# Will this change to a Trainium2 kernel pass its check?

The kernel runs 3 model parts in a row (opt350, modernb, gemma1b) on the 8 cores of one Trainium2 chip. It is written with Tile and Bass and kept as a source tree under src/, which a build step joins into one file. The check builds it, runs it in the instruction-level simulator with the race detector on, and compares the outputs with a reference. The source before the change passes.

## The change

~~~diff
--- a/src/common/arena.py
+++ b/src/common/arena.py
@@ -10,8 +10,8 @@
     "mid": (BASE + 40 * K, 16 * K),
     "eastmid": (BASE + 10 * K, 46 * K),
     "up": (BASE + 56 * K, 32 * K),
-    "down": (BASE + 88 * K, 33536),
-    "west": (BASE + 88 * K + 33536, 83 * K - 33536),
+    "down": (BASE + 88 * K, 27 * K),
+    "west": (BASE + 115 * K, 56 * K),
     "act": (BASE + 171 * K, 36 * K),
 }
 class Arena:
--- a/src/gemma1b/layer.py
+++ b/src/gemma1b/layer.py
@@ -15,7 +15,6 @@
 Gelu = mybir.ActivationFunctionType.Gelu_apprx_tanh
 def begin(cx, g):
     plan.load_gain(cx, g)
-    cx.pool.tick(cx.pool.eng.memset(g.pad, 0.0))
     g.shared = shares(cx, g)
 def keys(cx, g, s, after):
     g.staged[s] = cx.stream.load(*plan.cache(cx, "k", s, g.kst[s][:]), after=after)
@@ -30,6 +29,7 @@
     modernb_plan.load(cx, m, 3, [sent])
     values(cx, g, 1, [t.wo_free])
     g.w.update(cx.stream.run(plan.projections(cx, g, ("wv",)), after=[t.up_free], who=ZERO))
+    plan.mlp_load(cx, g, "wgate", [t.down_free], OTHERS, 0, WITH_MODERNB)
 def clear(cx, g, t):
     cache.clear_values(cx, g, [t.wo_free])
 def attention_weights(cx, g, m, t, sent):
@@ -37,9 +37,13 @@
     g.w.update(cx.stream.run(plan.projections(cx, g, ("wk", "wq")), after=[t.down_free], who=ZERO))
     values(cx, g, 0, g.keys_turned)
     g.w["wo"] = cx.stream.load(*plan.rows(cx, "w_o", g.wo[:]), after=[m.kv_used])
+    plan.mlp_load(cx, g, "wgate", [], OTHERS, WITH_MODERNB)
+WITH_MODERNB = 2
+AHEAD = 5
 def mlp_weights(cx, g, m):
-    for name, after in (("wgate", m.up_free), ("wup", m.up_free), ("wdown", m.picked)):
-        plan.mlp_load(cx, g, name, [after], OTHERS)
+    for who in (ZERO, OTHERS):
+        plan.mlp_load(cx, g, "wup", [m.up_free], who)
+    plan.mlp_load(cx, g, "wdown", [m.picked], OTHERS, 0, AHEAD)
 def small(cx, g):
     cache.clear_new(cx, g)
     g.weighted = factor_weights(cx, g)
@@ -48,7 +52,7 @@
     with section(cx, "gemma1b_tokens"):
         projected = project_tokens(cx, g, g.w, m.y1T, [m.picked])
         marks = heads(cx, g, m.y1T, projected)
-        for name in ("wgate", "wup", "wdown"):
+        for name in ("wgate", "wdown"):
             plan.mlp_load(cx, g, name, [marks[0]], ZERO)
 def attention(cx, g):
     with section(cx, "gemma1b_attention"):
@@ -63,7 +67,7 @@
         shifted = att.peak(cx, g, duo, full)
         mix = att.weigh(cx, g, r, duo, shifted, [value, *g.values])
         load_table(cx, Gelu)
-        project(cx, g, g.w, [mix])
+        plan.mlp_load(cx, g, "wdown", [project(cx, g, g.w, [mix])], OTHERS, AHEAD, 8)
         choose(cx, g)
         warm(cx, 12, cx.ring.peek(cx.pe))
 def feed(cx, g):
--- a/src/gemma1b/plan.py
+++ b/src/gemma1b/plan.py
@@ -10,9 +10,8 @@
     t.kT = m.place("g_kT", "east", 0, [128, OWN, 2, BLK, 128])
     t.kst = [m.place(f"g_kst{s}", "eastmid", 17408 + 8704 * s, [128, BLK, E]) for s in range(OWN)]
     t.v = m.place("g_v", "eastmid", 26112, [128, OWN, BLK + 1, E])
-    mlp = lambda lo: cx.down[:, lo:lo + KT * HID].rearrange("p (j c) -> p j c", j=KT)
-    t.wgate, t.wup = mlp(0), mlp(KT * HID)
-    t.pad = cx.down[:, 13824:2 * KT * HID]
+    mlp = lambda tile: tile[:, 0:KT * HID].rearrange("p (j c) -> p j c", j=KT)
+    t.wgate, t.wup = mlp(cx.up), mlp(cx.down)
     t.wdown = cx.low[0:HALF, 0:8 * D].rearrange("p (a n) -> p a n", a=8)
     view = lambda lo, n: cx.up[:, lo:lo + KT * n].rearrange("p (j c) -> p j c", j=KT)
     t.wk, t.wv, t.wq = view(0, E), view(KT * E, E), view(2 * KT * E, 1024)
@@ -98,18 +97,17 @@
         src = cx.ins["gemma1b_g_m2"][q * OUT4:(q + 1) * OUT4].unsqueeze(0).to_broadcast([32, OUT4])
         cx.sp.eng.dma_start(out=t.gain4[32 * q:32 * q + 32, :], in_=src).then_inc(cx.gain_sem, 16)
     t.gain_in = (cx.gain_sem, 64)
-def mlp_load(cx, t, name, after, who):
+def mlp_load(cx, t, name, after, who, lo=0, hi=9):
     tile, src = getattr(t, name), cx.ins[f"gemma1b_w_{name[1:]}"]
     first, n = (FF - ZERO_HID, ZERO_HID) if who == ZERO else ((cx.sp.pid + 6) % 7 * HID, HID)
     if name != "wdown":
-        w = src[:, bass.ds(first, n)].rearrange("(a p) n -> p a n", p=128)
-        parts = [(tile[:, :, 0:n], w)]
+        parts = [(tile[:, lo:hi, 0:n], src[:, bass.ds(first, n)].rearrange("(a p) n -> p a n", p=128)[:, lo:hi, :])]
     else:
         full = n // HALF
-        parts = [(tile[:, 0:full, :], src[bass.ds(first, full * HALF), :].rearrange("(a p) n -> p a n", p=HALF))]
-        if n % HALF:
-            rest = src[first + full * HALF:first + n, :].unsqueeze(1)
-            parts.append((tile[0:n % HALF, full:full + 1, :], rest))
+        w = src[bass.ds(first, full * HALF), :].rearrange("(a p) n -> p a n", p=HALF)
+        parts = [(tile[:, lo:min(hi, full), :], w[:, lo:min(hi, full), :])]
+        if n % HALF and hi > full:
+            parts.append((tile[0:n % HALF, full:full + 1, :], src[first + full * HALF:first + n, :].unsqueeze(1)))
     for dst, w in parts:
         t.w[name] = t.w.get(name, []) + cx.stream.load(dst, w, after, who)
 
--- a/src/modernb/plan.py
+++ b/src/modernb/plan.py
@@ -8,7 +8,7 @@
     t.wv = m.place("m_wv", "west", 9216, [128, KT, D])
     t.wq = m.place("m_wq", "west", 18432, [128, KT, D])
     view = lambda tile, lo, tiles, n: tile[:, lo:lo + tiles * n].rearrange("p (j c) -> p j c", j=tiles)
-    cx.down = m.place("down", "down", 0, [128, 16704])
+    cx.down = m.place("down", "down", 0, [128, 2 * KT * FF])
     cx.low = m.place("low", "west", 27648, [128, (KT + HT) * D])
     t.wo, t.wdown = view(cx.low, 0, KT, D), view(cx.low, KT * D, HT, D)
     t.wgate, t.wup = view(cx.down, 0, KT, FF), view(cx.down, KT * FF, KT, FF)
--- a/src/opt350/layer.py
+++ b/src/opt350/layer.py
@@ -51,7 +51,7 @@
     with section(cx, "opt350_up_own", cx.sp, by_lanes=[t.hidT]):
         cx.pe.see(*t.x1)
         t.hid_own = hidden_own(cx, t, t.w)
-        loads(t.hid_own[-1])
+        loads(t.hid_own[3])
 def peers(cx, t, idle):
     with section(cx, "opt350_peers", by_lanes=[t.hidT]):
         idle()
--- a/src/opt350/project.py
+++ b/src/opt350/project.py
@@ -17,7 +17,8 @@
     for n in (0, 1):
         cut = slice(n * 512, (n + 1) * 512)
         last = pe.eng.matmul(acc[0:OWN, cut], lhsT=cx.ident[0:OWN, 0:OWN], rhs=t.xown[:, cut], start=False, stop=False)
-    return pe.tick(last)
+        mark = mark if n else pe.tick(last)
+    return mark
 def out_projection(cx, t, w, acc):
     pe = cx.pe
     pe.see(w["wo"])
~~~

## Review

The diff moves wgate to cx.up and wup to the start of cx.down, removes the memset of g.pad, and spreads the OTHERS loads: wgate just above clear and in attention_weights, wup and part of wdown in mlp_weights, the rest of wdown in attention. This first look opens src/gemma1b/layer.py to find where each hunk stands and which waits each load carries.

~~~text
$ cat -n src/gemma1b/layer.py | sed -n '1,80p'
1	from concourse import mybir
2	from src.common.section import section
3	from src.common.ahead import load_table, warm
4	from src.common.stream import OTHERS, ZERO
5	from src.gemma1b import attention as att
6	from src.gemma1b import cache, plan
7	from src.gemma1b.finish import finish, residual
8	from src.gemma1b.heads import heads, new_value
9	from src.gemma1b.heads import project as project_tokens
10	from src.gemma1b.heads import weights as factor_weights
11	from src.gemma1b.mlp import choose, down, hidden, shares
12	from src.gemma1b.project import project
13	from src.modernb import plan as modernb_plan
14	Exp = mybir.ActivationFunctionType.Exp
15	Gelu = mybir.ActivationFunctionType.Gelu_apprx_tanh
16	def begin(cx, g):
17	    plan.load_gain(cx, g)
18	    cx.pool.tick(cx.pool.eng.memset(g.pad, 0.0))
19	    g.shared = shares(cx, g)
20	def keys(cx, g, s, after):
21	    g.staged[s] = cx.stream.load(*plan.cache(cx, "k", s, g.kst[s][:]), after=after)
22	def values(cx, g, s, after=()):
23	    g.values += cx.stream.load(*plan.cache(cx, "v", s, g.v[:, s, 0:17, :]), after=after)
24	def turn_waiting(cx, g):
25	    cache.turn_keys(cx, g, cx.dve)
26	def turn_norming(cx, g):
27	    for _ in range(4):
28	        cache.turn_keys(cx, g, cx.act, cx.act)
29	def key_weights(cx, g, m, t, sent):
30	    modernb_plan.load(cx, m, 3, [sent])
31	    values(cx, g, 1, [t.wo_free])
32	    g.w.update(cx.stream.run(plan.projections(cx, g, ("wv",)), after=[t.up_free], who=ZERO))
33	def clear(cx, g, t):
34	    cache.clear_values(cx, g, [t.wo_free])
35	def attention_weights(cx, g, m, t, sent):
36	    modernb_plan.load(cx, m, 4, [sent])
37	    g.w.update(cx.stream.run(plan.projections(cx, g, ("wk", "wq")), after=[t.down_free], who=ZERO))
38	    values(cx, g, 0, g.keys_turned)
39	    g.w["wo"] = cx.stream.load(*plan.rows(cx, "w_o", g.wo[:]), after=[m.kv_used])
40	def mlp_weights(cx, g, m):
41	    for name, after in (("wgate", m.up_free), ("wup", m.up_free), ("wdown", m.picked)):
42	        plan.mlp_load(cx, g, name, [after], OTHERS)
43	def small(cx, g):
44	    cache.clear_new(cx, g)
45	    g.weighted = factor_weights(cx, g)
46	    cache.gains(cx, g)
47	def tokens(cx, g, m):
48	    with section(cx, "gemma1b_tokens"):
49	        projected = project_tokens(cx, g, g.w, m.y1T, [m.picked])
50	        marks = heads(cx, g, m.y1T, projected)
51	        for name in ("wgate", "wup", "wdown"):
52	            plan.mlp_load(cx, g, name, [marks[0]], ZERO)
53	def attention(cx, g):
54	    with section(cx, "gemma1b_attention"):
55	        load_table(cx, Exp)
56	        q = g.got[:, 0:16].rearrange("p (f h c) -> p f h c", f=2, h=4)
57	        k, v = (g.got[:, at:at + 4].rearrange("p (f c) -> p f c", f=2) for at in (16, 20))
58	        x = g.got[:, 24:36].rearrange("p (j c) -> p j c", j=6)
59	        cx.dve.tick(cx.dve.eng.tensor_copy(g.x[:, 0:6, :], x))
60	        cx.dve.tick(cx.dve.eng.tensor_copy(g.x[:, 6:9, :], x[:, 0:3, :]))
61	        r, duo, full = att.scores(cx, g, q, k, g.keys_turned)
62	        value = new_value(cx, g, v, [])
63	        shifted = att.peak(cx, g, duo, full)
64	        mix = att.weigh(cx, g, r, duo, shifted, [value, *g.values])
65	        load_table(cx, Gelu)
66	        project(cx, g, g.w, [mix])
67	        choose(cx, g)
68	        warm(cx, 12, cx.ring.peek(cx.pe))
69	def feed(cx, g):
70	    with section(cx, "gemma1b_mlp"):
71	        down(cx, g, g.w, [hidden(cx, g, g.w)])
72	        cx.sp.see(g.w["wdown"])
73	def last(cx, g):
74	    with section(cx, "gemma1b_residual"):
75	        rest = residual(cx, g)
76	    with section(cx, "gemma1b_finish"):
77	        finish(cx, g, rest)
~~~

Layer.py shows tokens (47-52) loading the ZERO weights after marks[0], and attention_weights (35-39) with ZERO projections. WITH_MODERNB=2 means wgate tiles 0-1 after t.down_free and 2-8 with an empty after list. The plan hunk leads here: where do wk, wv, wq, wo, wdown and the other tiles lie, and how long are they?

~~~text
$ cat -n src/gemma1b/plan.py | sed -n '1,80p'
1	from types import SimpleNamespace
2	from concourse import bass
3	from src.common.arena import F32
4	from src.common.stream import ZERO
5	from src.gemma1b.config import BLK, D, E, FF, HALF, HID, HID4, KT, OUT4, OWN, TOK, ZERO_HID
6	SMALL = 4608
7	def place(cx):
8	    m = cx.mem
9	    t = SimpleNamespace(w={}, turned_keys=0, keys_turned=[], staged={}, values=[])
10	    t.kT = m.place("g_kT", "east", 0, [128, OWN, 2, BLK, 128])
11	    t.kst = [m.place(f"g_kst{s}", "eastmid", 17408 + 8704 * s, [128, BLK, E]) for s in range(OWN)]
12	    t.v = m.place("g_v", "eastmid", 26112, [128, OWN, BLK + 1, E])
13	    mlp = lambda lo: cx.down[:, lo:lo + KT * HID].rearrange("p (j c) -> p j c", j=KT)
14	    t.wgate, t.wup = mlp(0), mlp(KT * HID)
15	    t.pad = cx.down[:, 13824:2 * KT * HID]
16	    t.wdown = cx.low[0:HALF, 0:8 * D].rearrange("p (a n) -> p a n", a=8)
17	    view = lambda lo, n: cx.up[:, lo:lo + KT * n].rearrange("p (j c) -> p j c", j=KT)
18	    t.wk, t.wv, t.wq = view(0, E), view(KT * E, E), view(2 * KT * E, 1024)
19	    t.wo = m.place("g_wo", "west", 0, [128, 8, D])
20	    t.mine = m.place("g_mine", "west", 50688, [HALF, 2, 4, 32])
21	    t.some = m.place("g_some", "west", 51200, [128, 8], F32)
22	    t.other = m.place("g_other", "west", 51232, [128, 1], F32)
23	    t.gain4 = m.place("g_gain4", "const", 2432, [128, OUT4])
24	    at = SMALL
25	    def small(name, shape, dtype=F32):
26	        nonlocal at
27	        size = (4 if dtype is F32 else 2)
28	        for n in shape[1:]:
29	            size *= n
30	        out = m.place(f"g_{name}", "act", at, shape, dtype)
31	        at += -(-size // 32) * 32
32	        return out
33	    bf = cx.ones.dtype
34	    t.pack = small("pack", [128, 8, 36], bf)
35	    t.got = small("got", [128, 36], bf)
36	    t.xq = small("xq", [128, KT, TOK], bf)
37	    t.xsq = small("xsq", [128, KT, TOK])
38	    t.xsum = small("xsum", [128, TOK])
39	    t.xsum6 = small("xsum6", [128, 6, TOK])
40	    t.part6 = small("part6", [128, 6, TOK])
41	    t.parts6 = small("parts6", [96, 3])
42	    t.ms6 = small("ms6", [96, 1])
43	    t.rstd6 = small("rstd6", [96, 1])
44	    t.diag6 = small("diag6", [96, 96])
45	    t.sq6 = small("sq6", [128, 6, 2, TOK])
46	    t.gain = small("gain", [128, 4, KT])
47	    t.gqk = small("gqk", [128, 5, 2])
48	    t.tail = small("tail", [1, 128], bf)
49	    t.x = small("x", [128, KT, OWN])
50	    t.xg1 = small("xg1", [128, KT, OWN])
51	    t.sq = small("sq", [128, KT, OWN])
52	    t.part2 = small("part2", [128, OWN], bf)
53	    t.ms2 = small("ms2", [128, OWN])
54	    t.rstd2 = small("rstd2", [128, OWN])
55	    t.vraw = small("vraw", [128, 2, TOK])
56	    t.qk = small("qk", [128, 5, 2, TOK])
57	    t.turn = small("turn", [128, 5, 2, TOK])
58	    t.turned = small("turned", [128, 5, 2, TOK])
59	    t.peak = small("peak", [128, 8])
60	    t.top = small("top", [8, 1])
61	    t.tops = small("tops", [8, OWN, BLK + 1, 4])
62	    t.pT = small("pT", [128, OWN, BLK + 1, 4], bf)
63	    t.sums = small("sums", [128, 8])
64	    t.rsum = small("rsum", [128, 8])
65	    t.mixT = small("mixT", [128, 8, OWN], bf)
66	    t.y = small("y", [128, KT, OWN])
67	    t.x2 = small("x2", [128, KT, OWN])
68	    t.x2all = small("x2all", [128, 8, KT, OWN])
69	    t.sq2 = small("sq2", [128, 8, KT, OWN])
70	    t.xg = small("xg", [128, KT, 32], bf)
71	    t.part4 = small("part4", [128, 32])
72	    t.high = small("high", [128, KT, 32], bf)
73	    t.low = small("low", [128, KT, 32], bf)
74	    t.ms4 = small("ms4", [128, 1])
75	    t.rstd4 = small("rstd4", [128, 1])
76	    t.sumsq = small("sumsq", [128, 1])
77	    t.gelu = small("gelu", [128, HID4], bf)
78	    t.hid = small("hid", [128, HID4], bf)
79	    t.hidT = small("hidT", [HALF, 2, 128], bf)
80	    t.part_out = small("part_out", [128, OUT4], bf)
~~~

Plan.py places wk, wv and wq in cx.up at columns 0 to 2 * KT * E + KT * 1024, and the new wgate starts at column 0 of the same tile. Which lines in all of src/ read or write the marks and tiles of the change: up_free, down_free, cx.up, cx.down, cx.low, wgate, wup, picked, hid_own, pad?

~~~text
$ grep -rnE 'up_free|down_free|wo_free|cx\.(up|down|low)\b|"wgate"|\.picked|hid_own|g\.pad|marks\[|ZERO_HID =|HID =|mlp_weights|attention_weights' src
src/opt350/config.py:6:HID = FF // 4
src/opt350/layer.py:42:        t.wo_free = marks[-1]
src/opt350/layer.py:53:        t.hid_own = hidden_own(cx, t, t.w)
src/opt350/layer.py:54:        loads(t.hid_own[-1])
src/opt350/layer.py:60:        t.up_free = cx.pe.last()
src/opt350/layer.py:68:        early, t.down_free = down(cx, t, t.w, acc, t.hid_own)
src/opt350/project.py:15:    add_row(cx, t, acc, 0, [w["rows0"], cx.marks["ones"]])
src/opt350/plan.py:14:    cx.up = m.place("up", "up", 0, [128, 16 * K])
src/opt350/plan.py:15:    t.wup = cx.up[:, 0:8 * K].rearrange("p (j c) -> p j c", j=KT)
src/opt350/plan.py:16:    t.wdown = cx.up[:, 8 * K:16 * K].rearrange("p (j c) -> p j c", j=HT)
src/opt350/attention.py:14:    cx.marks["vcols"] = turn_vectors(cx, t.vec, cx.side.duo, 0, N_FIRST)
src/opt350/attention.py:15:    cx.side.credit = [cx.marks["vcols"]]
src/opt350/ffn.py:25:    ring.give(r, marks[3], marks[7])
src/opt350/ffn.py:45:                        ring.give(r, *marks[-2:])
src/opt350/qkv.py:12:        pe.see(t.loaded[f"x{b}"], cx.marks["ident"])
src/opt350/qkv.py:33:        lane.see(pe.tick(last), cx.marks["vcols"])
src/gemma1b/config.py:6:HID = 928
src/gemma1b/config.py:7:ZERO_HID = FF - 7 * HID
src/gemma1b/layer.py:18:    cx.pool.tick(cx.pool.eng.memset(g.pad, 0.0))
src/gemma1b/layer.py:31:    values(cx, g, 1, [t.wo_free])
src/gemma1b/layer.py:32:    g.w.update(cx.stream.run(plan.projections(cx, g, ("wv",)), after=[t.up_free], who=ZERO))
src/gemma1b/layer.py:34:    cache.clear_values(cx, g, [t.wo_free])
src/gemma1b/layer.py:35:def attention_weights(cx, g, m, t, sent):
src/gemma1b/layer.py:37:    g.w.update(cx.stream.run(plan.projections(cx, g, ("wk", "wq")), after=[t.down_free], who=ZERO))
src/gemma1b/layer.py:40:def mlp_weights(cx, g, m):
src/gemma1b/layer.py:41:    for name, after in (("wgate", m.up_free), ("wup", m.up_free), ("wdown", m.picked)):
src/gemma1b/layer.py:49:        projected = project_tokens(cx, g, g.w, m.y1T, [m.picked])
src/gemma1b/layer.py:51:        for name in ("wgate", "wup", "wdown"):
src/gemma1b/layer.py:52:            plan.mlp_load(cx, g, name, [marks[0]], ZERO)
src/gemma1b/mlp.py:42:    for b, name in ((0, "wgate"), (1, "wup")):
src/gemma1b/plan.py:13:    mlp = lambda lo: cx.down[:, lo:lo + KT * HID].rearrange("p (j c) -> p j c", j=KT)
src/gemma1b/plan.py:15:    t.pad = cx.down[:, 13824:2 * KT * HID]
src/gemma1b/plan.py:16:    t.wdown = cx.low[0:HALF, 0:8 * D].rearrange("p (a n) -> p a n", a=8)
src/gemma1b/plan.py:17:    view = lambda lo, n: cx.up[:, lo:lo + KT * n].rearrange("p (j c) -> p j c", j=KT)
src/modernb/layer.py:24:        cx.marks["vcols"] = turn_vectors(cx, cx.later_vec, cx.side.take(cx.pe), N_FIRST, N_ROWS)
src/modernb/layer.py:25:        cx.side.credit = [cx.marks["vcols"]]
src/modernb/layer.py:71:        m.up_free = cx.pe.last()
src/modernb/layer.py:72:        m.picked = mlp.down(cx, m, m.w, acc, hid)
src/modernb/mlp.py:16:        for b, name in ((0, "wgate"), (1, "wup")):
src/modernb/mlp.py:41:    cx.act.see(t.picked)
(58 lines in all)
~~~

How do projections, rows and mlp_load in the remaining lines of src/gemma1b/plan.py choose their sources, widths and waits?

~~~text
$ cat -n src/gemma1b/plan.py | sed -n '81,116p'
81	    t.parts = small("parts", [128, D], bf)
82	    t.sum8 = small("sum8", [128, 32], bf)
83	    t.sum4 = small("sum4", [128, 32])
84	    t.squares = small("squares", [128, OUT4], bf)
85	    t.yg = small("yg", [128, OUT4])
86	    t.y2 = small("y2", [128, OUT4], bf)
87	    assert at <= 26176, at
88	    m.expose(t.pack, t.got, t.x2, t.x2all, t.part_out, t.parts, t.y2)
89	    return t
90	def cache(cx, name, s, tile):
91	    return (tile, cx.ins[f"gemma1b_{name}_past"][s, 0, :, :].rearrange("(p b) e -> p b e", b=BLK))
92	def rows(cx, name, tile):
93	    return (tile, cx.ins[f"gemma1b_{name}"][:, :].rearrange("(j p) n -> p j n", p=128))
94	def projections(cx, t, names):
95	    return {n: rows(cx, f"w_{n[1:]}", getattr(t, n)[:]) for n in names}
96	def load_gain(cx, t):
97	    for q in range(4):
98	        src = cx.ins["gemma1b_g_m2"][q * OUT4:(q + 1) * OUT4].unsqueeze(0).to_broadcast([32, OUT4])
99	        cx.sp.eng.dma_start(out=t.gain4[32 * q:32 * q + 32, :], in_=src).then_inc(cx.gain_sem, 16)
100	    t.gain_in = (cx.gain_sem, 64)
101	def mlp_load(cx, t, name, after, who):
102	    tile, src = getattr(t, name), cx.ins[f"gemma1b_w_{name[1:]}"]
103	    first, n = (FF - ZERO_HID, ZERO_HID) if who == ZERO else ((cx.sp.pid + 6) % 7 * HID, HID)
104	    if name != "wdown":
105	        w = src[:, bass.ds(first, n)].rearrange("(a p) n -> p a n", p=128)
106	        parts = [(tile[:, :, 0:n], w)]
107	    else:
108	        full = n // HALF
109	        parts = [(tile[:, 0:full, :], src[bass.ds(first, full * HALF), :].rearrange("(a p) n -> p a n", p=HALF))]
110	        if n % HALF:
111	            rest = src[first + full * HALF:first + n, :].unsqueeze(1)
112	            parts.append((tile[0:n % HALF, full:full + 1, :], rest))
113	    for dst, w in parts:
114	        t.w[name] = t.w.get(name, []) + cx.stream.load(dst, w, after, who)
~~~

The grep showed m.up_free set at src/modernb/layer.py:71 and t.down_free at src/opt350/layer.py:68, and plan.py lines 101-114 showed that mlp_load passes who and after to stream.load. Since key_weights now uses t.down_free, where are these loading functions called, and in what order?

~~~text
$ grep -rnE 'key_weights|attention_weights|mlp_weights|gemma\w*\.(begin|tokens|attention|keys|clear|small|feed|last)|down_free|up_free|loads\(' src
src/opt350/layer.py:14:    t.loaded = cx.stream.run(plan.qkv_loads(cx, t))
src/opt350/layer.py:16:    t.w = cx.stream.run({**plan.small_loads(cx, t), **plan.out_load(cx, t)})
src/opt350/layer.py:19:    t.w.update(cx.stream.run({**plan.up_loads(cx, t, 0, 2), **plan.down_loads(cx, t, 0)}))
src/opt350/layer.py:54:        loads(t.hid_own[-1])
src/opt350/layer.py:60:        t.up_free = cx.pe.last()
src/opt350/layer.py:68:        early, t.down_free = down(cx, t, t.w, acc, t.hid_own)
src/opt350/layer.py:69:        loads(early)
src/opt350/plan.py:47:def qkv_loads(cx, t):
src/opt350/plan.py:53:def small_loads(cx, t):
src/opt350/plan.py:66:def up_loads(cx, t, lo, hi):
src/opt350/plan.py:69:def down_loads(cx, t, c):
src/gemma1b/layer.py:29:def key_weights(cx, g, m, t, sent):
src/gemma1b/layer.py:32:    g.w.update(cx.stream.run(plan.projections(cx, g, ("wv",)), after=[t.up_free], who=ZERO))
src/gemma1b/layer.py:35:def attention_weights(cx, g, m, t, sent):
src/gemma1b/layer.py:37:    g.w.update(cx.stream.run(plan.projections(cx, g, ("wk", "wq")), after=[t.down_free], who=ZERO))
src/gemma1b/layer.py:40:def mlp_weights(cx, g, m):
src/gemma1b/layer.py:41:    for name, after in (("wgate", m.up_free), ("wup", m.up_free), ("wdown", m.picked)):
src/modernb/layer.py:26:        loads(mark)
src/modernb/layer.py:43:        loads(m.q_used)
src/modernb/layer.py:71:        m.up_free = cx.pe.last()
src/modernb/layer.py:73:        loads()
src/schedule.py:35:            gemma.begin(cx, g)
src/schedule.py:43:            t.w.update(cx.stream.run(opt_plan.down_loads(cx, t, 1), [sent])), modernb.weights(cx, m, 1, [])))
src/schedule.py:47:        opt.up_own(cx, t, lambda sent: (gemma.keys(cx, g, 0, [sent, t.east_free]), gemma.keys(cx, g, 1, [t.wo_free]),
src/schedule.py:49:        opt.peers(cx, t, lambda: gemma.clear(cx, g, t))
src/schedule.py:58:        opt.down_own(cx, t, lambda sent: gemma.key_weights(cx, g, m, t, sent), lambda: gemma.turn_waiting(cx, g),
src/schedule.py:61:    modernb.queries(cx, m, lambda sent: gemma.attention_weights(cx, g, m, t, sent))
src/schedule.py:68:        modernb.feed(cx, m, acc, lambda: gemma.small(cx, g), lambda: gemma.mlp_weights(cx, g, m))
src/schedule.py:70:        gemma.tokens(cx, g, m)
src/schedule.py:72:    gemma.attention(cx, g)
src/schedule.py:79:        gemma.feed(cx, g)
src/schedule.py:82:    gemma.last(cx, g)
~~~

The lines of plan.py left open how stream.load treats after and who. Layer.py imports OTHERS and ZERO from src/common/stream.py: which queue and which semaphore does each load take, and does a wait for one worker also stand in the stream of the other workers?

~~~text
$ cat -n src/common/stream.py | sed -n '1,80p'
1	RING = 16
2	FULL = (7 << 18, 1 << 18)
3	START = (6 << 18, 1 << 19)
4	RUN = 8192
5	ZERO, OTHERS = ("zero",), ("others",)
6	ALL = ZERO + OTHERS
7	def cuts(n, parts):
8	    at = [n * i // parts for i in range(parts + 1)]
9	    return list(zip(at, at[1:]))
10	class Stream:
11	    def __init__(self, tc, lane):
12	        self.lane = lane
13	        self.ring = [tc.alloc_semaphore(f"stream{i}") for i in range(RING)]
14	        self.used = [()] * RING
15	        self.count = 0
16	        self.flying = []
17	        self.limit, self.size = START
18	    def load(self, dst, src, after=(), who=ALL):
19	        self.lane.see(*after)
20	        if dst.shape[0] > 16 and dst.shape[0] % 16:
21	            even = dst.shape[0] - dst.shape[0] % 16
22	            return [mark for cut in (slice(0, even), slice(even, dst.shape[0])) for mark in self.load(dst[cut], src[cut], (), who)]
23	        if len(dst.shape) == 2:
24	            return [self.piece(dst, src, 2 * dst.shape[0] * dst.shape[1], who)]
25	        rows, tiles, width = dst.shape
26	        marks = []
27	        for left, right in cuts(width, -(-2 * width // RUN)):
28	            size = 2 * rows * tiles * (right - left)
29	            for lo, hi in cuts(tiles, min(-(-size // self.size), tiles)):
30	                piece = (dst[:, lo:hi, left:right], src[:, lo:hi, left:right])
31	                marks.append(self.piece(*piece, size * (hi - lo) // tiles, who))
32	        return marks
33	    def piece(self, dst, src, size, who=ALL):
34	        turn, slot = divmod(self.count, RING)
35	        sem = self.ring[slot]
36	        self.lane.see(*self.used[slot])
37	        self.flying = [x for x in self.flying if x[0] not in self.used[slot]]
38	        while any(sum(n for _, n, cores in self.flying if core in cores) + size > self.limit for core in who):
39	            mark = next(mark for mark, _, cores in self.flying if set(cores) & set(who))
40	            self.lane.see(mark)
41	            self.flying = [x for x in self.flying if x[0] != mark]
42	        cond = None if who == ALL else self.lane.pid == 0 if who == ZERO else self.lane.pid != 0
43	        self.lane.eng.dma_start(out=dst, in_=src, cond=cond, max_dma_last_dim=RUN).then_inc(sem, 16)
44	        self.count += 1
45	        mark = (sem, 16 * (turn + 1))
46	        self.used[slot] = (mark,)
47	        self.flying.append((mark, size, who))
48	        return mark
49	    def run(self, loads, after=(), who=ALL):
50	        return {name: self.load(dst, src, after, who) for name, (dst, src) in loads.items()}
~~~

Stream.py lines 18-48 showed one lane that sees the after marks itself for every core, while who conditions the DMA and picks which flying loads count against the limit. The grep placed marks and project_tokens in src/gemma1b/layer.py:49-52, imported from heads.py. Does marks[0] cover every read of cx.up by the projections, and do cores other than 0 run those reads?

~~~text
$ cat -n src/gemma1b/heads.py | sed -n '1,75p'
1	from concourse import mybir
2	from src.common.consts import column
3	from src.common.matmul import standing
4	from src.gemma1b.config import BLK, D, E, EPS, OWN, TOK
5	ALU = mybir.AluOpType
6	X = mybir.AxisListType.X
7	Square = mybir.ActivationFunctionType.Square
8	N = 6 * TOK
9	def weights(cx, t):
10	    pool = cx.pool
11	    for i, (v, qk) in enumerate(((0.0, 1.0 / E), (1.0 / D, EPS / D), (EPS, EPS * EPS))):
12	        pool.do(pool.eng.memset(t.parts6[0:N, i:i + 1], qk))
13	        pool.do(pool.eng.memset(t.parts6[0:TOK, i:i + 1], v))
14	    return pool.last()
15	def project(cx, t, w, y1T, ready):
16	    pe, dve, ring = cx.pe, cx.dve, cx.ring
17	    dve.see(t.weighted, *ready)
18	    gain = lambda lo, hi: t.gain[:, 0, lo:hi].unsqueeze(2).to_broadcast([128, hi - lo, TOK])
19	    dve.tick(dve.eng.tensor_tensor(t.xq[:, 0:6, :], y1T[:], gain(0, 6), ALU.mult))
20	    pe.see(dve.tick(dve.eng.tensor_tensor(t.xq[:, 6:9, :], y1T[:, 0:3, :], gain(6, 9), ALU.mult)))
21	    r, duo = ring.take(pe)
22	    col = 0
23	    for name, tiles in (("wv", 2), ("wq", 8), ("wk", 2)):
24	        pe.see(w[name])
25	        full = standing(cx, duo[:, col:], getattr(t, name), t.xq, tiles, TOK)
26	        col += tiles * TOK
27	    dve.tick(dve.eng.tensor_tensor(t.xsq[:, 0:6, :], y1T[:], y1T[:], ALU.mult))
28	    dve.do(dve.eng.tensor_tensor(t.xsq[:, 6:9, :], y1T[:, 0:3, :], y1T[:, 0:3, :], ALU.mult))
29	    dve.do(dve.eng.tensor_reduce(t.xsum[:], t.xsq[:].rearrange("p j c -> p c j"), X, ALU.add))
30	    summed = dve.tick(dve.eng.tensor_copy(t.xsum6[:], t.xsum[:].unsqueeze(1).to_broadcast([128, 6, TOK])))
31	    return r, duo, full, summed
32	def heads(cx, t, y1T, projected):
33	    pe, act, dve, pool, ring = cx.pe, cx.act, cx.dve, cx.pool, cx.ring
34	    r, duo, full, summed = projected
35	    raw = duo[:, 0:2 * N].rearrange("p (h f c) -> p h f c", h=6, f=2)
36	    act.see(full)
37	    squared = act.tick(act.eng.activation(t.sq6[:], raw, Square))
38	    by_core = lambda x: x.rearrange("p a (r c) -> p a r c", r=8)
39	    x = t.pack[:, :, 24:36].rearrange("p r (j c) -> p j r c", j=6)
40	    read = act.tick(act.eng.copy(t.vraw[:], raw[:, 0]))
41	    copied = act.tick(act.eng.copy(x, by_core(y1T[:])))
42	    s, cells = ring.take(pe)
43	    pe.see(summed)
44	    dve.see(pe.tick(pe.eng.matmul(cells[0:N, 0:1], lhsT=t.xsum6[:].rearrange("p h c -> p (h c)"), rhs=cx.ones32[:, 0:1],
45	                                  start=True, stop=True)))
46	    dve.tick(dve.eng.tensor_scalar(t.ms6[:], cells[0:N, 0:1], t.parts6[0:N, 1:2], t.parts6[0:N, 2:3], op0=ALU.mult, op1=ALU.add))
47	    dve.see(squared)
48	    part = dve.tick(dve.eng.tensor_reduce(t.part6[:], t.sq6[:].rearrange("p h f c -> p h c f"), X, ALU.add))
49	    dve.see(read)
50	    qk = raw[:, 1:6]
51	    gain = t.gqk[:].unsqueeze(3).to_broadcast([128, 5, 2, TOK])
52	    dve.do(dve.eng.tensor_tensor(t.qk[:], qk, gain, ALU.mult))
53	    pe.see(part)
54	    sums = pe.tick(pe.eng.matmul(cells[0:N, 512:513], lhsT=t.part6[:].rearrange("p h c -> p (h c)"), rhs=cx.ones32[:, 0:1],
55	                                 start=True, stop=True))
56	    dve.see(sums)
57	    pool.see(dve.tick(dve.eng.tensor_scalar(t.ms6[:], cells[0:N, 512:513], t.parts6[0:N, 0:1], t.ms6[:], op0=ALU.mult, op1=ALU.add)))
58	    factor = pool.tick(pool.eng.tensor_tensor(t.rstd6[:], t.ms6[:], cx.mhalf[0:N, 0:1], ALU.pow))
59	    dve.do(dve.eng.tensor_scalar_mul(t.turn[:], t.qk[:], column(cx, "gemma1b_sin")))
60	    cos = column(cx, "gemma1b_cos")
61	    dve.tick(dve.eng.scalar_tensor_tensor(t.turned[:, :, 0, :], t.qk[:, :, 0, :], cos, t.turn[:, :, 1, :],
62	                                          op0=ALU.mult, op1=ALU.subtract))
63	    dve.tick(dve.eng.scalar_tensor_tensor(t.turned[:, :, 1, :], t.qk[:, :, 1, :], cos, t.turn[:, :, 0, :],
64	                                          op0=ALU.mult, op1=ALU.add))
65	    dve.see(factor)
66	    pe.see(dve.tick(dve.eng.tensor_scalar_mul(t.diag6[:], cx.ident32[0:N, 0:N], t.rstd6[:, 0:1])))
67	    dve.see(pe.tick(pe.eng.matmul(cells[:, 0:N], lhsT=cx.ones32[0:N, :], rhs=t.diag6[:], start=True, stop=True)))
68	    wide = by_core(cells[:, 0:N].rearrange("p (h c) -> p h c", h=6))
69	    for f in (0, 1):
70	        out = t.pack[:, :, 8 * f:8 * f + 8].rearrange("p r (h c) -> p h r c", h=4)
71	        dve.tick(dve.eng.tensor_tensor(out, by_core(t.turned[:, 0:4, f, :]), wide[:, 1:5], ALU.mult))
72	    last = []
73	    dve.see(copied)
74	    for at, src, h in ((16, t.turned[:, 4, :, :], 5), (20, t.vraw, 0)):
75	        out = t.pack[:, :, at:at + 4].rearrange("p r (f c) -> p f r c", f=2)
~~~

The grep gave src/schedule.py:35-82 as the callers of key_weights, attention_weights, mlp_weights and tokens. Under which conditions per core and in what order do these callers stand?

~~~text
$ cat -n src/schedule.py | sed -n '24,84p'
24	    place_consts(cx)
25	    t, m, g = opt_plan.place(cx), modernb_plan.place(cx), gemma_plan.place(cx)
26	    y0_in, y0_slots = gathered(cx, "y0_in", 96, 1024)
27	    y1_in, y1_slots = gathered(cx, "y1_in", 48, 768)
28	    acc = cx.duos[3]
29	    flat = lambda x: x[:, :, :].rearrange("p a c -> p (a c)")
30	    with exchange.alltoall(cx, t.heads[:], t.mixT[:], "R p (S c) -> S p R c") as heads:
31	        with section(cx, "opt350_heads"):
32	            opt.begin(cx, t, lambda: modernb.tables(cx, m))
33	            modernb.begin(cx, m)
34	            build_consts32(cx)
35	            gemma.begin(cx, g)
36	            opt.heads(cx, t)
37	        heads.send()
38	        heads.finish()
39	    tokens = [[flat(t.x1P[:, d, 4 * h:4 * h + 4, :]) for d in range(3)] for h in (0, 1)]
40	    sums = [[flat(x) for x in half] for half in t.part_in]
41	    with exchange.four(cx, tokens[0] + tokens[1] + sums[0] + sums[1], 2) as peers:
42	        modernb.constants(cx, m, lambda: opt.open_project(cx, t), lambda spare: opt.spread_gains(cx, t, spare), lambda sent: (
43	            t.w.update(cx.stream.run(opt_plan.down_loads(cx, t, 1), [sent])), modernb.weights(cx, m, 1, [])))
44	        opt.project(cx, t)
45	        for h in (0, 1):
46	            peers.send(tokens[h], [flat(t.x1T[:, 4 * h:4 * h + 4, :])] * 3)
47	        opt.up_own(cx, t, lambda sent: (gemma.keys(cx, g, 0, [sent, t.east_free]), gemma.keys(cx, g, 1, [t.wo_free]),
48	                                        modernb.weights(cx, m, 2, [])))
49	        opt.peers(cx, t, lambda: gemma.clear(cx, g, t))
50	        peers.send(sums[0], [flat(x) for x in t.part_out[0]])
51	        opt.peers_rest(cx, t)
52	        peers.send(sums[1], [flat(x) for x in t.part_out[1]])
53	        modernb.slots(cx, m)
54	    pieces = lambda x: [flat(x[:, 6 * h:6 * h + 6, :]) for h in (0, 1)]
55	    links = {-2: ([flat(m.kv[0])], [flat(m.last)]), -1: (pieces(m.kv[1]), pieces(m.mine)),
56	             1: (pieces(m.kv[2]), pieces(m.mine)), 2: ([flat(m.kv[3])], [flat(m.first)])}
57	    with exchange.neighbours(cx, links):
58	        opt.down_own(cx, t, lambda sent: gemma.key_weights(cx, g, m, t, sent), lambda: gemma.turn_waiting(cx, g),
59	                     lambda: gemma.turn_norming(cx, g))
60	        modernb.keys(cx, m, t.y0, t.y0_marks, lambda: opt.rest(cx, t))
61	    modernb.queries(cx, m, lambda sent: gemma.attention_weights(cx, g, m, t, sent))
62	    with exchange.long(cx, [y0_slots, y1_slots]) as rows:
63	        modernb.windows(cx, m, acc)
64	        rows.send(0, t.y0[:])
65	    modernb.attention(cx, m, acc)
66	    with exchange.gather(cx, g.x2all[:].rearrange("p r j c -> p r (j c)"), g.x2[:].rearrange("p j c -> p (j c)"),
67	                         "R p c -> S p R c") as x2:
68	        modernb.feed(cx, m, acc, lambda: gemma.small(cx, g), lambda: gemma.mlp_weights(cx, g, m))
69	    with exchange.from_zero(cx, g.got[:], [g.pack[:, r, :] for r in range(8)]):
70	        gemma.tokens(cx, g, m)
71	    modernb.out(cx, m, acc)
72	    gemma.attention(cx, g)
73	    x2.send()
74	    rows.send(1, m.y1[:])
75	    x2.finish()
76	    quarter = [slice(288 * q, 288 * q + 288) for q in range(4)]
77	    with exchange.to_zero(cx, [[g.parts[16 * r:16 * r + 16, cut] for cut in quarter] for r in range(1, 8)],
78	                          [g.part_out[32 * q:32 * q + 16, :] for q in range(4)], rows):
79	        gemma.feed(cx, g)
80	    store(cx, outs[0], t.y0, y0_in, 96)
81	    store(cx, outs[1], m.y1, y1_in, 48)
82	    gemma.last(cx, g)
83	    for q, cut in enumerate(quarter):
84	        (nc.sync, nc.scalar)[q % 2].dma_start(out=outs[2][:, cut], in_=g.y2[32 * q:32 * q + 16, :])
~~~

The diff lets loads in src/opt350/layer.py wait on hid_own[3] and the grep showed down_free at line 68. When does key_weights run against the assignment of t.down_free, and what does t.up_free cover?

~~~text
$ cat -n src/opt350/layer.py | sed -n '20,80p'
20	    build_consts(cx)
21	    t.masks = build_masks(cx, t)
22	    t.w["xown"] = plan.load_own(cx, t)
23	    t.vec = load_vectors(cx, cx.act, FIRST_VECTORS)
24	    dve = cx.dve
25	    dve.tick(dve.eng.memset(t.shift[:], 0.0))
26	    t.ones = dve.tick(dve.eng.memset(t.v[:, :, :, 64:65], 1.0))
27	def heads(cx, t):
28	    attention(cx, t)
29	def open_project(cx, t):
30	    t.open = cx.ring.take(cx.pe)
31	    mark = open_projection(cx, t, t.w, t.open[1])
32	    warm(cx, 5, cx.ring.peek(cx.pe))
33	    return mark
34	def spread_gains(cx, t, spare):
35	    warm(cx, 2, cx.ring.take(cx.pe, spare)[1])
36	    spread_rows(cx, t)
37	    warm(cx, 4, cx.duos[spare])
38	def project(cx, t):
39	    with section(cx, "opt350_project"):
40	        r, acc = t.open
41	        marks = out_projection(cx, t, t.w, acc)
42	        t.wo_free = marks[-1]
43	        warm(cx, 9, cx.side.take(cx.pe))
44	        open_down(cx, t, cx.side.duo, t.w)
45	        s, duo = cx.ring.take(cx.pe)
46	        t.x1 = first_norm(cx, t, acc, marks, duo)
47	        warm(cx, 5, cx.ring.peek(cx.pe))
48	        cx.ring.give(r, t.scaled[0], t.scaled[1])
49	        cx.ring.give(s, *t.x1)
50	def up_own(cx, t, loads):
51	    with section(cx, "opt350_up_own", cx.sp, by_lanes=[t.hidT]):
52	        cx.pe.see(*t.x1)
53	        t.hid_own = hidden_own(cx, t, t.w)
54	        loads(t.hid_own[-1])
55	def peers(cx, t, idle):
56	    with section(cx, "opt350_peers", by_lanes=[t.hidT]):
57	        idle()
58	        own_base(cx, t, cx.duos[3])
59	        t.hid_peers = hidden_peers(cx, t)
60	        t.up_free = cx.pe.last()
61	        down_turned(cx, t, t.w, 0, t.hid_peers)
62	def peers_rest(cx, t):
63	    with section(cx, "opt350_peers_rest", by_lanes=[t.hidT]):
64	        down_turned(cx, t, t.w, 1, t.hid_peers)
65	def down_own(cx, t, loads, waiting, norming):
66	    acc = cx.duos[3]
67	    with section(cx, "opt350_down_own", by_lanes=[t.hidT, t.y0], apart=[cx.act]):
68	        early, t.down_free = down(cx, t, t.w, acc, t.hid_own)
69	        loads(early)
70	        waiting()
71	        marks = add_peers(cx, t, acc)
72	        norming()
73	        warm(cx, 8)
74	        second_norm(cx, t, acc, marks)
75	def rest(cx, t):
76	    norm_rest(cx, t)
~~~

Heads.py:23-25 reads wv, wq and wk in cx.up with no core test inside project, and the load order in schedule.py:58, 61 and 70 puts the OTHERS wgate loads before tokens. Lines 1-75 did not show marks[0]. Does from_zero or any branch keep cores 1 to 7 from these reads?

~~~text
$ grep -rnE 'pid\b|\.If\(|def from_zero|def (weights|load|loads|standing)\(|"w[kvq]",|is_zero|return last|def section' src
src/opt350/causal.py:21:    return last
src/opt350/plan.py:50:    w = {n: (getattr(t, n)[:], ins[f"opt350_w_{n[1]}"][:, :].rearrange("(p j) n -> p j n", j=KT)) for n in ("wq", "wk", "wv")}
src/opt350/plan.py:52:    return {n: every[n] for n in ("x0", "x1", "wq", "wk", "x2", "x3", "wv", "x4", "x5")}
src/opt350/plan.py:61:    src = cx.ins["opt350_x"][bass.ds(cx.pool.pid * OWN, OWN), :]
src/gemma1b/layer.py:32:    g.w.update(cx.stream.run(plan.projections(cx, g, ("wv",)), after=[t.up_free], who=ZERO))
src/gemma1b/layer.py:37:    g.w.update(cx.stream.run(plan.projections(cx, g, ("wk", "wq")), after=[t.down_free], who=ZERO))
src/gemma1b/mlp.py:32:    dve.do(dve.eng.tensor_copy(t.other[:], t.some[:, bass.ds(dve.pid, 1)]))
src/gemma1b/plan.py:103:    first, n = (FF - ZERO_HID, ZERO_HID) if who == ZERO else ((cx.sp.pid + 6) % 7 * HID, HID)
src/gemma1b/heads.py:9:def weights(cx, t):
src/gemma1b/heads.py:23:    for name, tiles in (("wv", 2), ("wq", 8), ("wk", 2)):
src/gemma1b/heads.py:80:    return last[1], copied
src/modernb/layer.py:31:def weights(cx, m, batch, after):
src/modernb/plan.py:62:BATCHES = ((("wk", 0, 3),), (("wk", 3, 6), ("wv", 0, 6), ("wq", 0, 2)), (("wq", 2, 6), ("wgate", 0, 4)),
src/modernb/plan.py:64:def load(cx, t, batch, after=()):
src/modernb/bands.py:39:    start = dve.pid * OWN
src/schedule.py:18:    cx.nc.sync.dma_start(out=out[rows:8 * rows, :], in_=tile[rows:8 * rows, :], cond=cx.sp.pid == 0, max_dma_last_dim=4096)
src/common/section.py:19:def section(cx, name, closer=None, by_lanes=(), apart=()):
src/common/core.py:29:            lane.pid = lane.eng.partition_id()
src/common/stream.py:18:    def load(self, dst, src, after=(), who=ALL):
src/common/stream.py:42:        cond = None if who == ALL else self.lane.pid == 0 if who == ZERO else self.lane.pid != 0
src/common/matmul.py:1:def standing(cx, out, w, x, tiles, n, first=0):
src/common/exchange.py:44:                self.cc.remote_dma(slot, src, remote_sem=here, pid=arm.pa.pnc ^ d, routing_id=arm.pa.rid,
src/common/exchange.py:59:        cc.remote_sem_update(here, pid=arm.pa.pnc, routing_id=arm.pa.rid, dma_engine_mask=TO_ZERO, local_sem=read)
src/common/exchange.py:78:                    cc.remote_dma(slot, src, remote_sem=here, pid=to.pnc, routing_id=to.rid, dma_engine_mask=mask,
src/common/exchange.py:86:def from_zero(cx, slot, sources):
src/common/exchange.py:97:                    cc.remote_dma(slot, sources[r], remote_sem=here, pid=to.pnc, routing_id=to.rid, dma_engine_mask=mask,
src/common/exchange.py:117:                self.cc.remote_dma(self.slots[i][rank - 1], source, remote_sem=here, pid=to.pnc, routing_id=to.rid,
src/common/exchange.py:146:                    cc.remote_dma(slot, src, remote_sem=here, pid=to.pnc, routing_id=to.rid, dma_engine_mask=TO_ZERO,
src/build.py:158:def load(name):
~~~

No branch on a core number encloses the PE reads of cx.up in project, and heads returns last[1] as marks[0]. The OTHERS wgate DMAs of cx.up tiles 2 to 8 are not among the marks that PE sees at heads.py:24. The section of schedule.py:68 and 70 comes from src/common/section.py: does its boundary order PE behind SP and its DMAs?

~~~text
$ cat -n src/common/section.py | sed -n '1,60p'
1	from contextlib import contextmanager
2	def names_in(instructions):
3	    aps = [getattr(a, "bass_ap", None) for i in instructions for a in (*i.ins, *i.outs)]
4	    return {ap.tensor.name for ap in aps if ap is not None}
5	class Open:
6	    def __init__(self, cx, closer):
7	        self.cx, self.closer, self.done, self.count = cx, closer, {}, 0
8	    def close(self, tensors):
9	        self.closer.eng.wait_ge(*self.closer.last()).then_inc(self.cx.fin, 1)
10	        self.count += 1
11	        return self.set(self.count, tensors)
12	    def set(self, count, tensors):
13	        self.done[(self.cx.fin, count)] = [t[:] for t in tensors]
14	        return count
15	    def free(self, marks, *tensors):
16	        self.closer.see(*marks)
17	        self.close(tensors)
18	@contextmanager
19	def section(cx, name, closer=None, by_lanes=(), apart=()):
20	    nc, closer = cx.nc, closer or cx.pool
21	    cx.in_order()
22	    before = {i.name for i in nc.all_instructions()}
23	    state = Open(cx, closer)
24	    with cx.tc.tile_critical(name=name, done=state.done):
25	        entered = state.close([])
26	        yield state
27	        for lane in cx.lanes:
28	            if lane is not closer and lane.n and lane not in apart:
29	                closer.see(lane.last())
30	        seen = names_in(i for i in nc.all_instructions() if i.name not in before)
31	        early = {ap.tensor.name for aps in state.done.values() for ap in aps}
32	        late = [t for t in cx.mem.tensors() if t.name in seen - early]
33	        private = {t.name for t in late if cx.mem.private(t)} | {t.name for t in by_lanes}
34	        state.set(entered, [t for t in late if t.name in private])
35	        state.close([t for t in late if t.name not in private])
36	    cx.in_order()
~~~

Section.py:20-35 shows closing by the closer, the pool lane by default, after lane.last() of the other lanes with n above 0 and not in apart, with no stream mark in it. Whether that covers SP depends on cx.in_order, cx.lanes and lane.last. Does anything in src/common/core.py put PE behind SP or behind DMA completion?

~~~text
$ cat -n src/common/core.py | sed -n '1,70p'
1	from src.common.arena import Arena
2	from src.common.lanes import Lane
3	from src.common.rings import DuoRing
4	from src.common.stream import Stream
5	class Core:
6	    def __init__(self, tc, ins, outs):
7	        nc = tc.nc
8	        self.tc, self.nc, self.ins, self.outs = tc, nc, ins, outs
9	        self.pe = Lane(tc, nc.tensor, "pe")
10	        self.act = Lane(tc, nc.scalar, "act")
11	        self.dve = Lane(tc, nc.vector, "dve")
12	        self.pool = Lane(tc, nc.gpsimd, "pool")
13	        self.sp = Lane(tc, nc.sync, "sp")
14	        self.lanes = (self.pe, self.act, self.dve, self.pool, self.sp)
15	        self.fin = tc.alloc_semaphore("fin")
16	        self.mem = Arena(nc)
17	        self.duos = self.mem.duos
18	        self.stream = Stream(tc, self.sp)
19	        self.ring = DuoRing(self.duos[:3])
20	        self.marks, self.tables = {}, 0
21	        self.vec_sem = [tc.alloc_semaphore("vec_sp"), tc.alloc_semaphore("vec_act")]
22	        self.own_sem = tc.alloc_semaphore("own")
23	        self.gain_sem = tc.alloc_semaphore("gain")
24	        self.turn_sem = tc.alloc_semaphore("turn")
25	    def in_order(self):
26	        self.tc.no_sync_barrier()
27	    def read_pids(self, *lanes):
28	        for lane in lanes:
29	            lane.pid = lane.eng.partition_id()
~~~

Core.py:14 puts SP in cx.lanes, but in_order at line 26 is a no_sync_barrier, and section.py:27-29 sees only lane.last(), while the stream.py:43 DMAs increment ring semaphores. These lines show no order of PE behind the OTHERS wgate DMAs. Left unread: the opt350 marks, the other placements, and any indirect wait in modernb or exchange. Does the check report the race in cx.up?

## Verdict

1. The change moves gemma wgate into cx.up. For OTHERS it loads tiles 0-1 in key_weights after t.down_free, and tiles 2-8 in attention_weights with an empty after list.
2. Before, wk, wv and wq (ZERO only, plan.py:17-18) and wgate (cx.down) were apart. In cores 1-7 the projections read old bytes of cx.up, while no OTHERS load of gemma wrote there.
3. heads.py:23-25 runs on every core: no branch on a core number encloses these reads. PE reads g.wv, g.wq, g.wk, columns 0 to 13824 of cx.up; wgate writes columns 0 to 9 * 928 = 8352. PE sees w["wv"], w["wq"], w["wk"] only, not w["wgate"].
4. schedule.py:61 issues the load and :70 the reads. SP likely sees the wgate marks itself through the limit at stream.py:38-41, but section.py:27-29 and core.py:26 showed nothing that passes this to PE. Write and read on cores 1-7 are likely unordered. This weighs most.
5. ZERO wgate waits for marks[0]; heads.py:36-37 has ACT see full and DVE's qk work follows squared, so these reads are likely covered. The ZERO wup load waits m.up_free.
6. The removed pad: cx.down had 2 * 9 * 928 = 16704 columns and now fits 27 K bytes, 13824 columns, so the pad's columns from 13824 on no longer exist. ZERO's unused columns lie below 8352, likely in bytes already written.
7. Open: the earlier mark of open_projection, hid_own[3], the coverage of down_free, and indirect waits in modernb or exchange. They weigh less than step 4.

Forecast: data race.

## The check

~~~text
tile_stack_opt350_modernb_gemma1b.py: 49 modules, 2359 lines
E   concourse.bass_interp.WorkerRaceCondition: Worker process crashed during simulation: 2 (exit code 1), 3 (exit code 1), 4 (exit code 1), 5 (exit code 1), 6 (exit code 1), 8 (exit code 1)
E   Worker 2 raised bass_rust.RaceCondition: Single-core race (core 1)
E   READ(timed_kernel/up_110) without proper synchronization with prior op WRITE(timed_kernel/up_110) that updates stream10 to 128, but this READ only waited on stream10 >= 96. The prior op is SDMA packets on HWDGE queue of SP (qSPDynamicHW) engines 0,1,2,3,4,5,6,7,8,9,10,11,12,13,14,15 (#123 on engine 0).
E   Prior Instruction I-7696 :  SP DMACopy out=[dt.bfloat16@timed_kernel/up_110_set+1856:[[16384, 128], [1, 928]], R64[SP_bcreg0_lo:SP_bcreg0_hi]] in=[dt.bfloat16@gemma1b_w_gate_set:R[SP_tmp_20544][[6912, 128], [1, 928]], R64[SP_bcreg0_lo:SP_bcreg0_hi]] queue=qSPDynamicHW mode=Copy oob_is_err=False cce_op=AluOpType.bypass single_packet=False ant_dge_precooked=True  update:S[stream10]+=16 layer=timed_kernel
E   Current Instruction I-9245 :  PE Matmult wait:S[stream2]>=96 out=[dt.float32@duo1_set:[[1024, 128], [1, 16]]] in=[dt.bfloat16@timed_kernel/g_xq_211_set:[[144, 128], [1, 16]], dt.bfloat16@timed_kernel/up_110_set+2304:[[16384, 128], [1, 128]]] start_tensor_calc=True stop_tensor_calc=False tile_size=(128, 128) tile_position=(0, 0)  layer=timed_kernel
E   Prior WRITE AP: PhysicalAccessPattern(ap=[[16384, 128], [1, 928]], offset=1856, dtype=dt.bfloat16, dynamic_ap_info=None, memref='timed_kernel/up_110', memsetref='timed_kernel/up_110_set', shape_register=None, bass_ap=None)
E   Current READ AP: PhysicalAccessPattern(ap=[[16384, 128], [1, 128]], offset=2304, dtype=dt.bfloat16, dynamic_ap_info=None, memref='timed_kernel/up_110', memsetref='timed_kernel/up_110_set', shape_register=None, bass_ap=None)
E   Shadow view of prior WRITE:1264
E   Shadow view of current READ:716
E   Prior Instruction Traceback:
E     File "test_sim_stack_opt350_modernb_gemma1b.py", line 1161, in test_tile_stack_opt350_modernb_gemma1b
E       _rtest()
E     File "test_sim_stack_opt350_modernb_gemma1b.py", line 867, in test_tile_stack_opt350_modernb_gemma1b
E       _ret = tile_stack_opt350_modernb_gemma1b_kernel(tc, ins, outs)
E     File "src/main.py:8, in tile_stack_opt350_modernb_gemma1b_kernel
E       schedule__run(tc, ins, outs)
E     File "src/schedule.py:61, in schedule__run
E       modernb_layer__queries(cx, m, lambda sent: gemma1b_layer__attention_weights(cx, g, m, t, sent))
E     File "src/modernb/layer.py:43, in modernb_layer__queries
E       loads(m.q_used)
E     File "src/schedule.py:61, in <lambda>
E       modernb_layer__queries(cx, m, lambda sent: gemma1b_layer__attention_weights(cx, g, m, t, sent))
E     File "src/gemma1b/layer.py:40, in gemma1b_layer__attention_weights
E       gemma1b_plan__mlp_load(cx, g, "wgate", [], common_stream__OTHERS, gemma1b_layer__WITH_MODERNB)
E     File "src/gemma1b/plan.py:112, in gemma1b_plan__mlp_load
E       t.w[name] = t.w.get(name, []) + cx.stream.load(dst, w, after, who)
E     File "src/common/stream.py:31, in load
E       marks.append(self.piece(*piece, size * (hi - lo) // tiles, who))
E     File "src/common/stream.py:43, in piece
E       self.lane.eng.dma_start(out=dst, in_=src, cond=cond, max_dma_last_dim=common_stream__RUN).then_inc(sem, 16)
E   Current Instruction Traceback:
E     File "test_sim_stack_opt350_modernb_gemma1b.py", line 1161, in test_tile_stack_opt350_modernb_gemma1b
E       _rtest()
E     File "test_sim_stack_opt350_modernb_gemma1b.py", line 867, in test_tile_stack_opt350_modernb_gemma1b
E       _ret = tile_stack_opt350_modernb_gemma1b_kernel(tc, ins, outs)
E     File "src/main.py:8, in tile_stack_opt350_modernb_gemma1b_kernel
E       schedule__run(tc, ins, outs)
E     File "src/schedule.py:70, in schedule__run
E       gemma1b_layer__tokens(cx, g, m)
E     File "src/gemma1b/layer.py:53, in gemma1b_layer__tokens
...
E     File "src/common/matmul.py:7, in common_matmul__standing
E       last = pe.eng.matmul(out[:, i * n:(i + 1) * n], lhsT=w[:, j, at:at + 128], rhs=x[:, j], start=j == 0,
E   caused by RuntimeError: in instruction I-9245: OpDebugInfo(OpDebugInfoData { op_name: None, tensorizer_id: None, filename: Some("tile_stack_opt350_modernb_gemma1b.py"), lineno: Some(703), bass_funcname: Some("common_matmul__standing"), kernel_name: Some("test_tile_stack_opt350_modernb_gemma1b:timed_kernel"), 
E   (The other workers' errors are in this exception's `raised`, and on stderr.)
1 failed
~~~

## Finding the cause

The output answers the question: PE matmul I-9245 reads columns from 2304 of up while the SP DMA for wgate tile 2 (1856 to 2784) on stream10 to 128 is unawaited. The stream marks lie in w["wgate"]. core.py:2 imports Lane from src/common/lanes.py: how does see treat a list of marks and ones already met?

~~~text
$ cat -n src/common/lanes.py | sed -n '1,60p'
1	class Lane:
2	    def __init__(self, tc, engine, name):
3	        self.eng = engine
4	        self.sem = tc.alloc_semaphore(name)
5	        self.n = 0
6	        self.seen = {}
7	    def tick(self, inst):
8	        inst.then_inc(self.sem, 1)
9	        self.n += 1
10	        return (self.sem, self.n)
11	    def last(self):
12	        return (self.sem, self.n)
13	    def see(self, *marks):
14	        for mark in marks:
15	            if isinstance(mark, list):
16	                self.see(*mark)
17	                continue
18	            sem, count = mark
19	            if count > self.seen.get(sem.num, 0):
20	                self.eng.wait_ge(sem, count)
21	                self.seen[sem.num] = count
22	    def do(self, inst):
23	        mark = self.tick(inst)
24	        self.see(mark)
25	        return mark
~~~

Lanes.py:13-21 answers the question: see takes nested lists, and emits a wait only where the count is above the one seen. At heads.py:23-24 the marks of the OTHERS wgate loads can be added before the first projection read. Does that order clear the race in up, and does any other race or wait then appear?

The message names up_110 on core 1: PE matmul I-9245 reads 128 columns from column 2304, while the SP DMA I-7696 writes columns 1856 to 2784 (tile 2 of wgate) and raises stream10 to 128; PE had waited on stream10 only to 96. The change placed wgate in cx.up and added its OTHERS load in attention_weights (src/gemma1b/layer.py:40, from src/schedule.py:61). project in src/gemma1b/heads.py:23-25 runs on every core, so cores 1 to 7 read g.wv in the same bytes at src/schedule.py:70, although their results are unused there. PE sees the marks of wv, wq and wk, whose DMAs are skipped on those cores, but not those of wgate. The lines read show nothing that orders PE behind these wgate DMAs.

~~~diff
--- a/src/gemma1b/heads.py
+++ b/src/gemma1b/heads.py
@@ -18,6 +18,7 @@
     gain = lambda lo, hi: t.gain[:, 0, lo:hi].unsqueeze(2).to_broadcast([128, hi - lo, TOK])
     dve.tick(dve.eng.tensor_tensor(t.xq[:, 0:6, :], y1T[:], gain(0, 6), ALU.mult))
     pe.see(dve.tick(dve.eng.tensor_tensor(t.xq[:, 6:9, :], y1T[:, 0:3, :], gain(6, 9), ALU.mult)))
+    pe.see(w["wgate"])
     r, duo = ring.take(pe)
     col = 0
     for name, tiles in (("wv", 2), ("wq", 8), ("wk", 2)):
~~~

The check likely passes: PE waits for the OTHERS wgate marks before it reads cx.up, and these loads were issued in key_weights and attention_weights, so no wait cycle should arise. The loads stay early and the layout stays. The unread opt350 marks remain a smaller risk.

~~~text
tile_stack_opt350_modernb_gemma1b.py: 49 modules, 2360 lines
Relative error of output 0 in the simulator: 3.932e-03
Relative error of output 1 in the simulator: 6.187e-03
Relative error of output 2 in the simulator: 8.826e-03
1 passed
~~~

## Why

The change moved gemma wgate from cx.down into cx.up, where wk, wv and wq also lie, and issued its OTHERS loads of tiles 2 to 8 in attention_weights. project in src/gemma1b/heads.py reads the projections on every core, although their loads are conditioned on core 0. On core 1 a PE matmul read up from column 2304, while the SP DMA writing columns 1856 to 2784 raised stream10 to 128 and PE had waited only to 96: RaceCondition. With only pe.see(w["wgate"]) added before those reads, the check passed. In these runs, PE's projection reads of cx.up raced when OTHERS wgate DMAs wrote the same columns and PE had not waited for them, and held without such DMAs or after that wait.

Read before the verdict: src/gemma1b/layer.py:1-80, src/gemma1b/plan.py:1-80, src/gemma1b/plan.py:81-116, src/common/stream.py:1-80, src/gemma1b/heads.py:1-75, src/schedule.py:24-84, src/opt350/layer.py:20-80, src/common/section.py:1-60, src/common/core.py:1-70.
